# Will this change to a Trainium2 kernel pass its check?

The kernel runs 3 model parts in a row (aimv2, helium, llama1b) on the 8 cores of one Trainium2 chip. It is written with Tile and Bass and kept as a source tree under src/, which a build step joins into one file. The check builds it, runs it in the instruction-level simulator with the race detector on, and compares the outputs with a reference. The source before the change passes.

## The change

~~~diff
--- a/src/common/arena.py
+++ b/src/common/arena.py
@@ -20,12 +20,12 @@
     rows=(0, 1, 2, 3), q=4, k=5, v=6, table=7,
     scores=(0, 1, 2, 3), weights=(4, 7), mix=(5, 6), project=(7, 1, 2, 3),
     gate=(4, 4, 6, 4), up=(5, 5, 7, 5), hidden=(0, 1), down=((6, 7), (2, 3), (2, 3), (2, 3)),
-    fold=(2, 6, 2, 2), out=(2, 3, 0, 3),
+    fold=(2, 6, 2, 0), out=(2, 3, 0, 3),
 )
 HELIUM = SimpleNamespace(
     norm=(1, 0), raw=(6, 6, 4), swapped=(7, 7, 5), scores=((6, 7), (6, 7), (4, 5)), weights=(0, 1), project=(2, 6, 7),
 )
-LLAMA1B = SimpleNamespace(chain=3, qkv=2, past=2, values=2, keys=(4, 5))
+LLAMA1B = SimpleNamespace(chain=3, qkv=2, past=2, values=2, keys=(2, 3, 4, 5))
 class Arena:
     def __init__(self, nc, stack):
         self.nc = nc
--- a/src/helium/loads.py
+++ b/src/helium/loads.py
@@ -8,11 +8,13 @@
         src = k.ins[f"helium_w_{name}"][first : first + 1024, :].rearrange("(k p) c -> p k c", p=P)
         loads.append((w, w[:, :, c : c + n], src))
     return loads
-def load_angles(k, b, after):
+def load_angles(k, b):
     loads = [(raw, raw[:], k.ins[name][:, :].rearrange("(t p) c -> p t c", p=P)) for raw, name in ((b.cosn, "helium_cos"), (b.sinn, "helium_sin"))]
-    k.stream.load("load_angles", loads, after=after)
+    k.stream.load("load_angles", loads)
 def load_front(k, b, after):
-    k.stream.load("load_helium", rows(k, b, 0) + rows(k, b, 1), after=after)
+    low, high = rows(k, b, 0), rows(k, b, 1)
+    k.stream.load("load_helium", low[:1] + high, after=after)
+    k.stream.load("load_helium_kv", low[1:], queue="scalar", after=after)
 def load_back(k, b, after):
     src = k.ins["helium_w_o"][:, :].rearrange("(k p) c -> p k c", p=P)
     k.stream.load("load_helium_o", pieces(b.wo, b.wo[:], src, 8), after=after)
--- a/src/llama1b/cache.py
+++ b/src/llama1b/cache.py
@@ -19,5 +19,5 @@
     lane.over(bank, c.keysT)
 def steps(k, c):
     act, dve = (k.act, k.nc.scalar.copy), (k.dve, k.nc.vector.tensor_copy)
-    return [(turn, c, 2 * i, BANKS[i % 2], *(act, dve)[i % 2]) for i in range(4)]
+    return [(turn, c, 2 * i, BANKS[i], *(act, dve)[i % 2]) for i in range(4)]
 
--- a/src/llama1b/plan.py
+++ b/src/llama1b/plan.py
@@ -16,16 +16,14 @@
     "xs": ([P, 2, SEQS], BF16),
     "ownT": ([SEQS, QUARTERS, P], BF16),
     "mixq": ([P, QUARTERS, HEAD], BF16),
+    "trigr": ([SEQS, 2, 2, 32], F32),
 }
-FRONT = {
+TURN_A = {"turnA": ([SEQS, HEADS + 1, HEAD], F32), "vnew": ([SEQS, HEAD], BF16)}
+TURN_B = {"turnB": ([SEQS, HEADS + 1, HEAD], F32), "knew": ([P, SEQS], BF16)}
+TURNED = {"turned": ([SEQS, HEADS + 1, HEAD], BF16)}
+SPREAD = {
+    "spread": ([P, PAIRS * (ROWS + 8)], BF16),
     "trig": ([SEQS, 2, 2, 32], F32),
-    "trigr": ([SEQS, 2, 2, 32], F32),
-    "turnA": ([SEQS, HEADS + 1, HEAD], F32),
-    "turnB": ([SEQS, HEADS + 1, HEAD], F32),
-    "turned": ([SEQS, HEADS + 1, HEAD], BF16),
-    "spread": ([P, PAIRS * (ROWS + 8)], BF16),
-    "knew": ([P, SEQS], BF16),
-    "vnew": ([SEQS, HEAD], BF16),
 }
 TAIL = {
     "sq": ([P, KT, SEQS], BF16),
@@ -47,9 +45,12 @@
         self.at = {}
         self.lay(CACHE, arena.ENTRY, arena.ENTRY_END)
         self.lay(FRONT_A, arena.TWIN2, arena.TWIN2_END)
-        self.lay(FRONT_B, arena.WEIGHTS1, arena.WEIGHTS1 + 6 * arena.K)
+        self.lay(SPREAD, self.lay(FRONT_B, arena.WEIGHTS1, arena.WEIGHTS1 + 4 * arena.K), arena.WEIGHTS1 + 6 * arena.K)
         self.lay(BACK, arena.RECEIVE, arena.RECEIVE + 8 * arena.K)
         self.lay(EARLY, work_at, arena.WORK2_END)
-        self.lay(FRONT, arena.HIDDEN1, arena.HIDDEN1_END)
+        rows = arena.HIDDEN1
+        self.lay(TURN_A, rows, rows + 1408)
+        self.lay(TURN_B, rows + 2 * 1408, rows + 3 * 1408)
+        self.lay(TURNED, rows + 4 * 1408, rows + 4 * 1408 + 704)
         self.lay(TAIL, self.receive(RECEIVE, receive_at, arena.RECEIVE_END), arena.SLAB)
 
--- a/src/llama1b/scores.py
+++ b/src/llama1b/scores.py
@@ -42,7 +42,7 @@
         nc.tensor.matmul(new[0:ROWS, 0:SEQS], c.spread[:, j * ROWS : (j + 1) * ROWS], c.knew[:], start=j == 0, stop=False)
     c.at["scored new"] = pe.add(nc.tensor.matmul(new[0:ROWS, 0:SEQS], ident[0:ROWS, 0:ROWS], k.consts.own_key[:], start=False, stop=True))
     pe.over(c.spread, c.knew, c.keysT, past, new)
-def weights(k, c):
+def exponents(k, c):
     nc, act, dve = k.nc, k.act, k.dve
     past, new = k.bank[PASTS], k.bank[NEW]
     dve.wait(c.at["scored"])
@@ -54,9 +54,11 @@
     act.wait(n)
     act.add(softmax.exponents(nc, c.weights[:, 0:PAST], past[0:ROWS, :], c.nmax[:, 2:3], c.rsum[:, 0:1]))
     n = act.add(softmax.exponents(nc, c.weights[:, PAST:], new[0:ROWS, 0:SEQS], c.nmax[:, 2:3], c.rsum[:, 1:2]))
-    k.give(n, PASTS, NEW)
+    c.at["powered"] = k.give(n, PASTS, NEW)
     act.over(past, new, c.nmax)
-    dve.wait(n)
+def divide(k, c):
+    nc, dve = k.nc, k.dve
+    dve.wait(c.at["powered"])
     n = dve.add(nc.vector.tensor_tensor(c.rsum[:, 2:3], c.rsum[:, 0:1], c.rsum[:, 1:2], ALU.add))
     dve.wait(n)
     c.at["weighed"] = softmax.divide(k, c.weights[:], c.rsum[:, 2:3], c.rinv[:])
--- a/src/schedule.py
+++ b/src/schedule.py
@@ -45,11 +45,11 @@
     return [
         (a_loads.load_entry, a),
         (consts.first,), CUT,
-        (a_loads.load_index,), (a_loads.load_mlp, a),
+        (a_loads.load_index,), (a_loads.load_mlp, a), (h_loads.load_angles, b),
         (warm, 7, 4), (turn, a, 0), (copy, a, 0, dve), (squares, a, 0), (warm, 7, 3), CUT,
         (gains.turn, 7, 1), CUT,
         (turn, a, 1), (copy, a, 1, dve), (squares, a, 1), (turn, a, 2), (copy, a, 2, dve), (squares, a, 2),
-        (turn, a, 3), (copy, a, 3, dve), (squares, a, 3), (warm, 7, 1), (a_norm.roots, a),
+        (turn, a, 3), (copy, a, 3, dve), (squares, a, 3), (warm, 7, 1), (a_norm.roots, a), (l_loads.load_cache, c, "k", [0], []),
         (a_loads.load_own, a),
         (consts.rest,), (h_weights.constants, b), CUT,
     ]
@@ -74,7 +74,7 @@
         (project, a, 1), (send_x1, a, 1), gain(dve, a.wg, range(3)), (mix, a, 0),
         (project, a, 2), (send_x1, a, 2), (send_mix, a, 0), gain(dve, a.wg, range(3, 8)), gain(act, a.wu, range(2)),
         (project, a, 3), (send_x1, a, 3), gain(dve, a.wu, range(4, 8)), gain(act, a.wu, range(2, 4)), (warm, 4, 6),
-        (sq, a, 1, dve), (h_loads.load_angles, b, [a.x1R[1]]), (h_loads.load_front, b, [a.x1R[1]]),
+        (sq, a, 1, dve), (h_loads.load_front, b, [a.x1R[1]]),
         (up, a, 1, 0), (sums, a, 1), (roots, a, 1), (up, a, 1, 1), (activate, a, 1),
         (up, a, 2, 0), (sq, a, 2, dve), (turn, a, 1), (h_weights.twice, b), (sums, a, 2), (roots, a, 2), (warm, 2, 1),
         (down, a, 1, dve, act), (send_down, a, 1),
@@ -91,26 +91,28 @@
     swap, values, table, rotate, own = h_qkv.swap, h_qkv.values, h_norm.table, h_qkv.rotate, h_project.own_columns
     mix = lambda t: [(h_att.mix, b, t, 0), (h_att.mix, b, t, 1), (h_att.send, b, t)]
     return [
-        (sq, a, b, 0, act), (h_loads.load_back, b, [a.zR[0]]), (l_loads.load_queries, c, [a.zR[0]]), (l_loads.load_cache, c, "k", [0], [a.zR[0]]),
+        (sq, a, b, 0, act), (h_loads.load_back, b, [a.zR[0]]), (l_loads.load_queries, c, [a.zR[0]]),
         (products, a, b, 0, 0), (sums, b, 0), (roots, b, 0), (products, a, b, 0, 1), (rounded, b, 0), (values, b, 0), (swap, b, 0), (table, b, 0),
         (turn, a, 3), (rotate, b, 0), (own, a, b, 0), (warm, 4, 3),
         (scores, b, 0, 0), (scores, b, 0, 1), (fold, a, 2), (send_z, a, 2), (warm, 4, 3), (divide, b, 0, 0), (weights, b, 0, 0, dve), (warm, 4, 1),
         (divide, b, 0, 1), (weights, b, 0, 1, dve), (warm, 4, 1), *mix(0),
-        (down, a, 3, dve, act), (send_down, a, 3), (a_up.squares, a, 0, act), (up, a, 0, 0), (a_up.sums, a, 0), (a_up.roots, a, 0), (a_fold.rows, a, 1),
+        (down, a, 3, dve, act), (send_down, a, 3), (a_up.squares, a, 0, act), (up, a, 0, 0), (a_fold.rows, a, 1),
         (sq, a, b, 1, dve), (products, a, b, 1, 0), (sums, b, 1), (roots, b, 1), (products, a, b, 1, 1), (rounded, b, 1), (values, b, 1),
+        (a_up.sums, a, 0), (a_up.roots, a, 0),
         (h_project.run, b, 0), (l_loads.load_front, c, [b.mixR[0]]), (l_loads.load_cache, c, "k", [1], [b.mixR[0]]),
-        (swap, b, 1), (l_enter.pick, b, c), (l_enter.send, c), (table, b, 1), (rotate, b, 1), (own, a, b, 1), (fold, a, 3), (send_z, a, 3),
-        (up, a, 0, 1), (a_up.activate, a, 0), keys[0], (scores, b, 1, 0), (scores, b, 1, 1), (a_fold.rows, a, 2), (a_fold.rows, a, 3),
-        (turn, a, 0), (divide, b, 1, 0), (divide, b, 1, 1), keys[1], (warm, 3, 2),
+        (swap, b, 1), (l_enter.pick, b, c), (l_enter.send, c), (table, b, 1), (rotate, b, 1), (own, a, b, 1),
+        (scores, b, 1, 0), (scores, b, 1, 1), keys[0], (fold, a, 3), (send_z, a, 3), keys[1], (up, a, 0, 1), (a_fold.rows, a, 2),
         (l_enter.gain, c), (l_loads.load_cache, c, "v", [0, 1], [c.xR]), (l_loads.load_back, c, [c.xR]),
-        (l_qkv.products, c, 0), (l_enter.sums, c), (l_enter.roots, c), (l_qkv.tables, c), (l_qkv.scale_tables, c), (l_qkv.products, c, 1),
-        (l_qkv.rotate, c), (weights, b, 1, 0, act), (weights, b, 1, 1, act), keys[2], keys[3], *mix(1), (outputs.send_first, a, b), (outputs.store_first, a, b),
-        (l_scores.spread, c), (warm, 2, 2), (l_scores.scores, c), (sq, a, b, 2, dve), (l_scores.weights, c),
-        (products, a, b, 2, 0), (sums, b, 2), (products, a, b, 2, 1), (rounded, b, 2), (l_mix.turn, c), (roots, b, 2), (values, b, 2), (swap, b, 2),
-        (l_mix.values, c), (table, b, 2), (rotate, b, 2), (own, a, b, 2), (warm, 6, 1), (l_mix.lift, c), (l_mix.send, c),
+        (divide, b, 1, 0), (divide, b, 1, 1), (l_qkv.products, c, 0), (l_enter.sums, c), (l_enter.roots, c), (a_up.activate, a, 0),
+        (l_qkv.tables, c), (l_qkv.scale_tables, c), (l_qkv.products, c, 1),
+        (l_qkv.rotate, c), (weights, b, 1, 0, act), (weights, b, 1, 1, act), keys[2], keys[3],
+        (l_scores.spread, c), *mix(1), (turn, a, 0), (a_fold.rows, a, 3), (outputs.send_first, a, b), (l_scores.scores, c), (sq, a, b, 2, dve),
+        (l_scores.exponents, c), (products, a, b, 2, 0), (sums, b, 2), (roots, b, 2), (products, a, b, 2, 1), (l_scores.divide, c), (rounded, b, 2),
+        (l_mix.turn, c), (table, b, 2), (swap, b, 2), (values, b, 2),
+        (l_mix.values, c), (rotate, b, 2), (own, a, b, 2), (warm, 6, 2), (l_mix.lift, c), (l_mix.send, c),
         (scores, b, 2, 0), (scores, b, 2, 1), (down, a, 0, dve, act), (send_down, a, 0), (divide, b, 2, 0), (divide, b, 2, 1),
-        (weights, b, 2, 0, dve), (weights, b, 2, 1, act), *mix(2), (l_project.run, b, c), (h_project.run, b, 1), (fold, a, 0), (a_fold.rows, a, 0),
-        (warm, 3, 6), (h_project.run, b, 2),
+        (weights, b, 2, 0, dve), (weights, b, 2, 1, act), *mix(2), (outputs.store_first, a, b), (l_project.run, b, c), (h_project.run, b, 1), (fold, a, 0),
+        (a_fold.rows, a, 0), (warm, 3, 2), (h_project.run, b, 2),
         (outputs.send_last, a, b, c), (outputs.store_last, a, b, c),
     ]
 
~~~

## Review

The diff moves the llama1b tiles turnA, vnew, turnB, knew and turned into slots at arena.HIDDEN1 and puts spread and trig after FRONT_B. Starting from that hunk, which offsets do the names HIDDEN1, WEIGHTS1, ENTRY and TWIN2 have, and which PSUM banks do fold, PASTS and keys share?

~~~text
$ cat -n src/common/arena.py | sed -n '1,70p'
1	from types import SimpleNamespace
2	from src.common.types import BF16, F32, P
3	SLAB = 207 * 1024
4	BANKS = 8
5	K = 1024
6	ENTRY, ENTRY_KEYS, ENTRY_END = 0, 16 * K, 24 * K
7	WEIGHTS1, WEIGHTS1_END = 24 * K, 49 * K
8	WORK1, WORK1_END = 49 * K, 88 * K
9	SOFTMAX1 = WORK1
10	HEADS1 = WORK1 + 8 * K
11	HIDDEN1, HIDDEN1_END = WORK1 + 12 * K, WORK1 + 12 * K + 7040
12	DOWN1 = WORK1_END - 11 * K
13	WEIGHTS2, WEIGHTS2_END = 88 * K, 112 * K
14	TWIN2, TWIN2_END = WEIGHTS2 + 8 * K, WEIGHTS2 + 16 * K
15	WORK2, WORK2_END = 112 * K, 132 * K
16	CONSTS, CONSTS_END = 132 * K, 136 * K
17	RECEIVE, RECEIVE_END = 136 * K, 206 * K
18	assert RECEIVE_END <= SLAB
19	AIMV2 = SimpleNamespace(
20	    rows=(0, 1, 2, 3), q=4, k=5, v=6, table=7,
21	    scores=(0, 1, 2, 3), weights=(4, 7), mix=(5, 6), project=(7, 1, 2, 3),
22	    gate=(4, 4, 6, 4), up=(5, 5, 7, 5), hidden=(0, 1), down=((6, 7), (2, 3), (2, 3), (2, 3)),
23	    fold=(2, 6, 2, 2), out=(2, 3, 0, 3),
24	)
25	HELIUM = SimpleNamespace(
26	    norm=(1, 0), raw=(6, 6, 4), swapped=(7, 7, 5), scores=((6, 7), (6, 7), (4, 5)), weights=(0, 1), project=(2, 6, 7),
27	)
28	LLAMA1B = SimpleNamespace(chain=3, qkv=2, past=2, values=2, keys=(4, 5))
29	class Arena:
30	    def __init__(self, nc, stack):
31	        self.nc = nc
32	        self.slab = stack.enter_context(nc.sbuf_tensor("slab", [P, SLAB // 2], BF16))
33	        self.base = nc.sbuf_base - SLAB
34	        self.bank = [stack.enter_context(nc.psum_tensor(f"bank{i}", [P, 512], F32)) for i in range(BANKS)]
35	        self.used = {}
36	    def place(self, name, shape, dtype, at, end=SLAB):
37	        size = 2 if dtype == BF16 else 4
38	        for n in shape[1:]:
39	            size *= n
40	        assert at % 64 == 0 and at + size <= end, (name, at, size, end)
41	        tensor = self.nc.alloc_sbuf_tensor_at(name, list(shape), dtype, offset=self.base + at)
42	        self.used[name] = (at, at + size)
43	        return tensor, -(-(at + size) // 64) * 64
44	    def lay(self, places, at, end, prefix=""):
45	        out = {}
46	        for name, (shape, dtype) in places.items():
47	            out[name], at = self.place(prefix + name, shape, dtype, at, end)
48	        return out, at
49	def wide(bank):
50	    return bank.bitcast(BF16)
~~~

HIDDEN1 is WORK1 + 12 K and spans 7040 bytes, five strides of 1408; in the diff aimv2 fold 0 stays on bank 2, while fold 3 moves from bank 2 to bank 0. From the diff's llama1b/plan.py hunk: which tiles stand in each list, and do spread, trig and trigr fit?

~~~text
$ cat -n src/llama1b/plan.py | sed -n '1,75p'
1	from src.common import arena
2	from src.common.places import Places, per
3	from src.common.types import BF16, CORES, F32, P
4	from src.llama1b.config import HEAD, HEADS, KT, OUT, PAIRS, PAST, QUARTERS, ROWS, SEQS, TILES
5	CACHE = {
6	    **per(2, "kc", [P, SEQS // 2, TILES, HEAD], BF16),
7	    "vc": ([P, SEQS, TILES, HEAD], BF16),
8	    "keysT": ([P, PAIRS, PAST], BF16),
9	}
10	FRONT_A = {"wq": ([P, KT, HEADS * HEAD], BF16)}
11	FRONT_B = {"wkv": ([P, CORES, 2, 2, HEAD], BF16)}
12	BACK = {"wo": ([P, KT, OUT], BF16)}
13	EARLY = {
14	    "cosn": ([SEQS, 32], BF16),
15	    "sinn": ([SEQS, 32], BF16),
16	    "xs": ([P, 2, SEQS], BF16),
17	    "ownT": ([SEQS, QUARTERS, P], BF16),
18	    "mixq": ([P, QUARTERS, HEAD], BF16),
19	}
20	FRONT = {
21	    "trig": ([SEQS, 2, 2, 32], F32),
22	    "trigr": ([SEQS, 2, 2, 32], F32),
23	    "turnA": ([SEQS, HEADS + 1, HEAD], F32),
24	    "turnB": ([SEQS, HEADS + 1, HEAD], F32),
25	    "turned": ([SEQS, HEADS + 1, HEAD], BF16),
26	    "spread": ([P, PAIRS * (ROWS + 8)], BF16),
27	    "knew": ([P, SEQS], BF16),
28	    "vnew": ([SEQS, HEAD], BF16),
29	}
30	TAIL = {
31	    "sq": ([P, KT, SEQS], BF16),
32	    "xg": ([P, KT, SEQS], BF16),
33	    "weights": ([ROWS, PAST + SEQS], BF16),
34	    "weightsT": ([P, TILES, ROWS], BF16),
35	    "mixs": ([P, 2, SEQS], BF16),
36	    "ys": ([SEQS, OUT], BF16),
37	    "mean": ([SEQS, 1], F32),
38	    "r": ([SEQS, 1], F32),
39	    "nmax": ([ROWS, 3], F32),
40	    "rsum": ([ROWS, 3], F32),
41	    "rinv": ([ROWS, 1], F32),
42	}
43	RECEIVE = {"xR": ([P, CORES, 2, SEQS], BF16), "mixR": ([P, CORES, 2, SEQS], BF16), "yN": ([SEQS, CORES, OUT], BF16)}
44	class Plan(Places):
45	    def __init__(self, arena_, work_at, receive_at):
46	        super().__init__(arena_, "l_")
47	        self.at = {}
48	        self.lay(CACHE, arena.ENTRY, arena.ENTRY_END)
49	        self.lay(FRONT_A, arena.TWIN2, arena.TWIN2_END)
50	        self.lay(FRONT_B, arena.WEIGHTS1, arena.WEIGHTS1 + 6 * arena.K)
51	        self.lay(BACK, arena.RECEIVE, arena.RECEIVE + 8 * arena.K)
52	        self.lay(EARLY, work_at, arena.WORK2_END)
53	        self.lay(FRONT, arena.HIDDEN1, arena.HIDDEN1_END)
54	        self.lay(TAIL, self.receive(RECEIVE, receive_at, arena.RECEIVE_END), arena.SLAB)
~~~

The lists were shown; whether they fit needs HEADS, PAIRS and SEQS. The plan of aimv2 is named a in schedule.py, so who in aimv2's plan lies at HIDDEN1, with which shapes per slot?

~~~text
$ cat -n src/aimv2/plan.py | sed -n '1,75p'
1	from src.aimv2.config import HIDDEN, KT, PARTS, STEP, TILES, TOKENS
2	from src.common import arena
3	from src.common.places import Places, per
4	from src.common.types import BF16, CORES, F32, P
5	ENTRY = {
6	    **per(TILES, "x", [P, KT * P], BF16),
7	    **per(2, "junk", [P, KT * P], BF16),
8	    "diag": ([P, 2, TILES, P], BF16),
9	    "table": ([P, TOKENS], F32),
10	}
11	TURNED = {"hT": ([P, KT, TOKENS], BF16)}
12	SQUARES = per(TILES, "sq", [P, KT, P], BF16)
13	WEIGHTS = {
14	    **per(PARTS, "w1", [P, 2, STEP, P], BF16),
15	    "w1v": ([P, KT, P], BF16),
16	    "wo": ([P, KT, P], BF16),
17	    "wg": ([P, KT, HIDDEN], BF16),
18	    "wu": ([P, KT, HIDDEN], BF16),
19	    "wd": ([P, 3, KT * P], BF16),
20	}
21	SOFTMAX = {**per(TILES, "P", [P, TOKENS], BF16), **per(TILES, "PT", [P, TILES, P], BF16)}
22	HEADS = {
23	    "qT": ([P, TOKENS], BF16),
24	    "kT": ([P, TOKENS], BF16),
25	    "v": ([P, TILES, P], BF16),
26	}
27	ROWS = {
28	    **per(2, "tanh", [P, HIDDEN], F32),
29	    **per(2, "gate", [P, HIDDEN], F32),
30	    **per(2, "hid", [P, HIDDEN], BF16),
31	}
32	WORK = {
33	    "xs": ([P, TILES, P], BF16),
34	    **per(TILES, "mixs", [P, P], BF16),
35	    **per(TILES, "x1f", [P, P], F32),
36	    **per(TILES, "x1s", [P, P], BF16),
37	    **per(TILES, "ys", [P, P], BF16),
38	    **per(TILES, "yn", [P, P], BF16),
39	    "ssq": ([P, TILES], F32),
40	    "r": ([P, TILES], F32),
41	    "high": ([P, TILES], BF16),
42	    "low": ([P, TILES], F32),
43	    **per(TILES, "nmax", [P, 1], F32),
44	    **per(TILES, "rsum", [P, 1], F32),
45	    **per(TILES, "rinv", [P, 1], F32),
46	    **per(TILES, "mean", [P, 1], F32),
47	    **per(TILES, "rh", [P, 1], F32),
48	    **per(TILES, "c", [P, 1], F32),
49	}
50	DOWN = {**per(TILES, "dns", [P, KT, P], BF16), **per(TILES, "hidT", [P, 3, P], BF16)}
51	RECEIVE = {
52	    **per(TILES, "mixR", [P, CORES, P], BF16),
53	    **per(TILES, "x1R", [P, CORES, P], BF16),
54	    **per(TILES, "dnR", [P, CORES, P], BF16),
55	    **per(TILES - 1, "zR", [P, CORES, P], BF16),
56	    **per(TILES, "yN", [P, CORES, P], BF16),
57	}
58	class Plan(Places):
59	    def __init__(self, arena_):
60	        super().__init__(arena_, "a_")
61	        self.at = {}
62	        self.lay(ENTRY, arena.ENTRY, arena.ENTRY_KEYS)
63	        self.lay(TURNED, arena.ENTRY_KEYS, arena.ENTRY_END)
64	        self.lay(SQUARES, arena.ENTRY_KEYS, arena.ENTRY_END)
65	        self.lay(WEIGHTS, arena.WEIGHTS1, arena.WEIGHTS1_END)
66	        self.lay(SOFTMAX, arena.SOFTMAX1, arena.HEADS1)
67	        self.lay(HEADS, arena.HEADS1, arena.HIDDEN1)
68	        self.lay(ROWS, arena.HIDDEN1, arena.HIDDEN1_END)
69	        self.lay(WORK, arena.HIDDEN1_END, arena.DOWN1)
70	        self.lay(DOWN, arena.DOWN1, arena.WORK1_END)
71	        self.receive_end = self.receive(RECEIVE, arena.RECEIVE, arena.RECEIVE_END)
~~~

The sizes of trig, spread and turnA need constants: which values do HEADS, PAIRS, ROWS, SEQS, HEAD, PAST, OUT and KT have, and where do the moved tiles appear in src?

~~~text
$ grep -rnE '^(HEAD|HEADS|PAIRS|ROWS|SEQS|PAST|QUARTERS|TILES|KT|OUT|CORES|P)\b.*=|c\.(trig|trigr|turnA|turnB|turned|knew|vnew|spread)\b' src
src/aimv2/config.py:2:TILES = TOKENS // 128
src/aimv2/config.py:4:KT = WIDTH // 128
src/aimv2/plan.py:22:HEADS = {
src/aimv2/plan.py:27:ROWS = {
src/common/types.py:8:P = 128
src/common/types.py:9:CORES = 8
src/llama1b/mix.py:29:        nc.tensor.matmul(mix[:, block(g)], c.ownT[:, g, :], c.vnew[:], start=g == 0, stop=False)
src/llama1b/mix.py:37:    pe.over(c.vnew, c.ownT, c.weightsT, c.vc)
src/llama1b/config.py:1:SEQS, WIDTH, HEAD, HEADS, PAST = 16, 2048, 64, 4, 512
src/llama1b/config.py:2:KT = 16
src/llama1b/config.py:3:TILES = PAST // 128
src/llama1b/config.py:4:PAIRS = SEQS // 2
src/llama1b/config.py:5:QUARTERS = 4
src/llama1b/config.py:7:ROWS = SEQS * HEADS
src/llama1b/config.py:8:OUT = 256
src/llama1b/scores.py:14:            inst = nc.tensor.transpose(out[s * HEAD : (s + 1) * HEAD, h, :], c.turned[:, h, :], ident[0:SEQS, 0:SEQS])
src/llama1b/scores.py:16:    pe.over(c.turned)
src/llama1b/scores.py:17:    matrix = c.spread[:].rearrange("p (j c) -> p j c", j=PAIRS)
src/llama1b/scores.py:26:            done.append(lane.add(nc.scalar.copy(c.knew[rows, :], out[rows, HEADS, :])))
src/llama1b/scores.py:29:            done.append(lane.add(nc.vector.tensor_copy(c.knew[rows, :], out[rows, HEADS, :])))
src/llama1b/scores.py:30:        lane.over(bank, c.spread, c.knew)
src/llama1b/scores.py:39:        inst = nc.tensor.matmul(past[0:ROWS, :], c.spread[:, j * ROWS : (j + 1) * ROWS], c.keysT[:, j, :], **one)
src/llama1b/scores.py:42:        nc.tensor.matmul(new[0:ROWS, 0:SEQS], c.spread[:, j * ROWS : (j + 1) * ROWS], c.knew[:], start=j == 0, stop=False)
src/llama1b/scores.py:44:    pe.over(c.spread, c.knew, c.keysT, past, new)
src/llama1b/qkv.py:10:        pool.add(g.tensor_copy(c.trig[:, 0, i, :], c.cosn[:]))
src/llama1b/qkv.py:11:        n = pool.add(g.tensor_scalar(c.trig[:, 1, i, :], c.sinn[:], sign, None, ALU.mult))
src/llama1b/qkv.py:14:    k.give(pool.add(g.memset(c.spread[:], 0.0)), "llama tables")
src/llama1b/qkv.py:15:    pool.over(c.cosn, c.sinn, c.trig, c.spread, c.ownT)
src/llama1b/qkv.py:18:    c.at["trigr"] = k.act.add(k.nc.scalar.activation(c.trigr[:], c.trig[:], ACT.Copy, scale=c.r[:]))
src/llama1b/qkv.py:19:    k.act.over(c.r, c.trig, c.trigr)
src/llama1b/qkv.py:33:    cos = c.trigr[:, 0, :, :].unsqueeze(1).to_broadcast([SEQS, N, 2, 32])
src/llama1b/qkv.py:34:    turnA, turnB = (x[:].rearrange("b h (s e) -> b h s e", s=2) for x in (c.turnA, c.turnB))
src/llama1b/qkv.py:38:        sin = c.trigr[:, 1, s, :].unsqueeze(1).to_broadcast([SEQS, N, 32])
src/llama1b/qkv.py:41:    c.at["rotated"] = dve.add(nc.vector.tensor_tensor(c.turned[:], c.turnA[:], c.turnB[:], ALU.add))
src/llama1b/qkv.py:42:    n = dve.add(nc.vector.tensor_scalar(c.vnew[:], bank[:, N * HEAD : COLUMNS], c.r[:], None, ALU.mult))
src/llama1b/qkv.py:44:    dve.over(k.bank[BANK], c.r, c.trigr, c.vnew, c.turnA, c.turnB, c.turned)
src/helium/config.py:2:TILES = TOKENS // 128
src/helium/config.py:3:KT = 8
src/helium/config.py:4:OUT = 256
~~~

The a.ROWS list at HIDDEN1 holds tanh0, tanh1, gate0, gate1, hid0, hid1. If HIDDEN is 352, turnA lands on tanh0, turnB on gate0 and turned on hid0. Those lines also showed SEQS 16, HEADS 4. The diff keeps up, activate and turn of tile 0: which slot does each use, and what is awaited?

~~~text
$ cat -n src/aimv2/mlp_up.py | sed -n '1,75p'
1	from src.aimv2.config import EPS, GAIN_M, HID, HIDDEN, KT, STAT, turn_of
2	from src.common import matmul, norms
3	from src.common.arena import AIMV2, wide
4	from src.common.types import ACT, ALU, P
5	GATE, UP, TURN = AIMV2.gate, AIMV2.up, AIMV2.hidden
6	def gains(k, p, lane, w, tiles):
7	    for i in tiles:
8	        g = k.consts.gains1[:, GAIN_M + i : GAIN_M + i + 1]
9	        if lane is k.act:
10	            n = lane.add(k.nc.scalar.activation(w[:, i, :], w[:, i, :], ACT.Copy, scale=g))
11	        else:
12	            n = lane.add(lane.engine.tensor_scalar(w[:, i, :], w[:, i, :], g, None, ALU.mult))
13	        p.at["gained", id(w), i] = n
14	    lane.over(w)
15	def squares(k, p, t, lane):
16	    p.at["squared", t] = norms.square(k, lane, p.sq[t][:], p.x1R[t][:])
17	    lane.over(p.x1R[t], p.sq[t])
18	def products(k, p, t, part):
19	    nc, i = k.nc, turn_of(t) % 2
20	    gate, up = k.bank[GATE[t]], k.bank[UP[t]]
21	    if part == 0:
22	        k.take(k.pe, GATE[t], UP[t])
23	    for j in range(part * KT // 2, (part + 1) * KT // 2):
24	        one = dict(start=j == 0, stop=j == KT - 1)
25	        k.pe.wait(p.at.get(("gained", id(p.wg), j)), p.at.get(("gained", id(p.wu), j)))
26	        nc.tensor.matmul(gate[:, 0:HIDDEN], p.x1R[t][:, j, :], p.wg[:, j, :], **one)
27	        inst = nc.tensor.matmul(up[:, 0:HIDDEN], p.x1R[t][:, j, :], p.wu[:, j, :], **one)
28	    p.at["multiplied", t] = k.pe.add(inst)
29	    k.pe.over(p.x1R[t], p.wg, p.wu, gate, up)
30	def sums(k, p, t):
31	    p.at["summed", t] = norms.sums(k, TURN[turn_of(t) % 2], p.sq[t], STAT, p.at["squared", t])
32	def roots(k, p, t):
33	    n = norms.root(k, TURN[turn_of(t) % 2], p.mean[t], p.rh[t], 4 * EPS, p.at["summed", t])
34	    p.at["rooted", t] = n
35	    k.dve.wait(n)
36	    p.at["halved", t] = k.dve.add(k.nc.vector.scalar_tensor_tensor(p.c[t][:], p.rh[t][:], 2.0, p.rh[t][:], ALU.mult, ALU.mult))
37	    k.dve.over(p.rh[t], p.c[t])
38	def activate(k, p, t):
39	    nc, i = k.nc, turn_of(t) % 2
40	    gate, up = k.bank[GATE[t]], k.bank[UP[t]]
41	    k.take(k.act, ("tanh", i))
42	    k.act.wait(p.at["multiplied", t], p.at["rooted", t])
43	    n = k.act.add(nc.scalar.activation(p.tanh[i][:], gate[:, 0:HIDDEN], ACT.Tanh, scale=p.rh[t][:]))
44	    k.act.over(p.rh[t])
45	    k.take(k.dve, ("gate", i), ("hid", i))
46	    k.dve.wait(n)
47	    n = k.dve.add(nc.vector.scalar_tensor_tensor(p.gate[i][:], p.tanh[i][:], 1.0, gate[:, 0:HIDDEN], ALU.add, ALU.mult))
48	    k.give(n, GATE[t], ("tanh", i))
49	    k.dve.over(gate, p.tanh[i])
50	    k.dve.wait(n, p.at["halved", t])
51	    n = k.dve.add(nc.vector.scalar_tensor_tensor(p.hid[i][:], up[:, 0:HIDDEN], p.c[t][:], p.gate[i][:], ALU.mult, ALU.mult))
52	    p.at["hidden", t] = k.give(n, UP[t], ("gate", i))
53	    k.dve.over(up, p.gate[i], p.c[t], p.hid[i])
54	def turn(k, p, t):
55	    nc, i = k.nc, turn_of(t) % 2
56	    bank = k.bank[TURN[i]]
57	    out = wide(bank)[:, 0 : 3 * P].rearrange("p (j c) -> p j c", j=3)
58	    k.take(k.pe, TURN[i])
59	    k.pe.wait(p.at["hidden", t])
60	    n = k.pe.add(matmul.turn_blocks(nc, out, p.hid[i], k.consts.ident, HID))
61	    k.give(n, ("hid", i))
62	    k.pe.over(p.hid[i])
63	    k.act.wait(n)
64	    k.act.add(nc.scalar.copy(p.hidT[t][:, 0:2, :], out[:, 0:2, :]))
65	    p.at["turned", t] = k.give(k.act.add(nc.scalar.copy(p.hidT[t][0:96, 2, :], out[0:96, 2, :])), TURN[i])
66	    k.act.over(bank, p.hidT[t])
~~~

The slot question for tile 0 is still open. The diff nests self.lay(FRONT_B) as an offset and class Plan inherits Places: does Places.lay return an end offset?

~~~text
$ cat -n src/common/places.py | sed -n '1,60p'
1	def per(n, name, shape, dtype):
2	    return {f"{name}{i}": (shape, dtype) for i in range(n)}
3	class Places:
4	    def __init__(self, arena_, prefix):
5	        self.arena, self.prefix = arena_, prefix
6	    def lay(self, places, at, end):
7	        tensors, at = self.arena.lay(places, at, end, self.prefix)
8	        for name, tensor in tensors.items():
9	            if name[-1].isdigit():
10	                self.__dict__.setdefault(name[:-1], []).append(tensor)
11	            else:
12	                self.__dict__[name] = tensor
13	        return at
14	    def receive(self, places, at, end):
15	        before = set(map(id, self.all_tensors()))
16	        at = self.lay(places, at, end)
17	        self.received = [t for t in self.all_tensors() if id(t) not in before]
18	        return at
19	    def all_tensors(self):
20	        out = []
21	        for name, value in self.__dict__.items():
22	            if name not in ("arena", "prefix", "received"):
23	                out += value if isinstance(value, list) else [value] if hasattr(value, "dtype") else []
24	        return out
~~~

The grep showed spread and trig written in src/llama1b/qkv.py and trig scaled at line 18: what does the pool wait for before writing them?

~~~text
$ cat -n src/llama1b/qkv.py | sed -n '1,60p'
1	from src.common import matmul
2	from src.common.arena import LLAMA1B
3	from src.common.types import ACT, ALU
4	from src.llama1b.config import COLUMNS, HEAD, HEADS, KT, SEQS
5	BANK = LLAMA1B.qkv
6	N = HEADS + 1
7	def tables(k, c):
8	    g, pool = k.nc.gpsimd, k.pool
9	    for i, sign in enumerate((-1.0, 1.0)):
10	        pool.add(g.tensor_copy(c.trig[:, 0, i, :], c.cosn[:]))
11	        n = pool.add(g.tensor_scalar(c.trig[:, 1, i, :], c.sinn[:], sign, None, ALU.mult))
12	    c.at["trig"] = n
13	    pool.add(g.memset(c.ownT[:], 0.0))
14	    k.give(pool.add(g.memset(c.spread[:], 0.0)), "llama tables")
15	    pool.over(c.cosn, c.sinn, c.trig, c.spread, c.ownT)
16	def scale_tables(k, c):
17	    k.act.wait(c.at["rooted"], c.at["trig"])
18	    c.at["trigr"] = k.act.add(k.nc.scalar.activation(c.trigr[:], c.trig[:], ACT.Copy, scale=c.r[:]))
19	    k.act.over(c.r, c.trig, c.trigr)
20	def products(k, c, part):
21	    nc, bank, q = k.nc, k.bank[BANK][0:SEQS, :], HEADS * HEAD
22	    if part == 0:
23	        k.take(k.pe, BANK)
24	        k.pe.wait(c.at["gained"])
25	    for i in range(part * KT // 2, (part + 1) * KT // 2):
26	        nc.tensor.matmul(bank[:, 0:q], c.xg[:, i, :], c.wq[:, i, :], start=i == 0, stop=False)
27	        inst = nc.tensor.matmul(bank[:, q:COLUMNS], c.xg[:, i, :], c.wkv[:, i // 2, :, i % 2, :], start=False, stop=i == KT - 1)
28	    c.at["multiplied"] = k.pe.add(inst)
29	    k.pe.over(c.xg, c.wq, c.wkv, k.bank[BANK])
30	def rotate(k, c):
31	    nc, dve, bank = k.nc, k.dve, k.bank[BANK][0:SEQS, :]
32	    heads = bank[:, 0 : N * HEAD].rearrange("b (h s e) -> b h s e", h=N, s=2)
33	    cos = c.trigr[:, 0, :, :].unsqueeze(1).to_broadcast([SEQS, N, 2, 32])
34	    turnA, turnB = (x[:].rearrange("b h (s e) -> b h s e", s=2) for x in (c.turnA, c.turnB))
35	    dve.wait(c.at["multiplied"], c.at["trigr"])
36	    dve.add(nc.vector.tensor_tensor(turnA, heads, cos, ALU.mult))
37	    for s in range(2):
38	        sin = c.trigr[:, 1, s, :].unsqueeze(1).to_broadcast([SEQS, N, 32])
39	        n = dve.add(nc.vector.tensor_tensor(turnB[:, :, s, :], heads[:, :, 1 - s, :], sin, ALU.mult))
40	    dve.wait(n)
41	    c.at["rotated"] = dve.add(nc.vector.tensor_tensor(c.turned[:], c.turnA[:], c.turnB[:], ALU.add))
42	    n = dve.add(nc.vector.tensor_scalar(c.vnew[:], bank[:, N * HEAD : COLUMNS], c.r[:], None, ALU.mult))
43	    c.at["vnew"] = k.give(n, BANK)
44	    dve.over(k.bank[BANK], c.r, c.trigr, c.vnew, c.turnA, c.turnB, c.turned)
~~~

Those lines showed: tile t uses slot turn_of(t) % 2, Places.lay returns its end offset, and llama tables writes trig, ownT and spread without an explicit wait. Open hazards: tile 0 on slot 1, w1v under spread, kc over x, trigr in EARLY, banks 0 and 2 to 5, and the queues. What does turn_of return, and where are over, take, give and load defined, and who else lies at these arena names?

~~~text
$ grep -rnE 'def (turn_of|over|take|give|wait|add|load|load_cache|place)\b|ORDER|arena\.(ENTRY|WEIGHTS1|WORK2|HIDDEN1|TWIN2|WEIGHTS2)|HELIUM\b|^(TOKENS|HIDDEN|PARTS|STEP|WIDTH)\b|TOKENS,.*=|order *=' src
src/aimv2/config.py:1:TOKENS, WIDTH, HEAD, HIDDEN = 512, 1024, 128, 352
src/aimv2/config.py:3:ORDER = (1, 2, 3, 0)
src/aimv2/config.py:5:PARTS, STEP = 2, 4
src/aimv2/config.py:11:def turn_of(t):
src/aimv2/config.py:12:    return ORDER.index(t)
src/aimv2/plan.py:62:        self.lay(ENTRY, arena.ENTRY, arena.ENTRY_KEYS)
src/aimv2/plan.py:63:        self.lay(TURNED, arena.ENTRY_KEYS, arena.ENTRY_END)
src/aimv2/plan.py:64:        self.lay(SQUARES, arena.ENTRY_KEYS, arena.ENTRY_END)
src/aimv2/plan.py:65:        self.lay(WEIGHTS, arena.WEIGHTS1, arena.WEIGHTS1_END)
src/aimv2/plan.py:67:        self.lay(HEADS, arena.HEADS1, arena.HIDDEN1)
src/aimv2/plan.py:68:        self.lay(ROWS, arena.HIDDEN1, arena.HIDDEN1_END)
src/aimv2/plan.py:69:        self.lay(WORK, arena.HIDDEN1_END, arena.DOWN1)
src/common/arena.py:25:HELIUM = SimpleNamespace(
src/common/arena.py:36:    def place(self, name, shape, dtype, at, end=SLAB):
src/common/gains.py:8:PARTS, STEP, PAIRS = 2, 4, 8
src/common/gains.py:11:        self.entry, _ = arena_.place("gain_entry", [PARTS, STEP * P], BF16, arena.HIDDEN1, arena.HIDDEN1_END)
src/common/core.py:15:    def take(self, lane, *names):
src/common/core.py:24:    def give(self, mark, *names):
src/common/stream.py:9:    def load(self, name, loads, queue="sync", after=()):
src/common/lanes.py:20:    def add(self, inst):
src/common/lanes.py:24:    def wait(self, *marks):
src/common/lanes.py:31:    def over(self, *tensors):
src/build.py:158:def load(name):
src/build.py:181:    def place(name):
src/llama1b/plan.py:48:        self.lay(CACHE, arena.ENTRY, arena.ENTRY_END)
src/llama1b/plan.py:49:        self.lay(FRONT_A, arena.TWIN2, arena.TWIN2_END)
src/llama1b/plan.py:50:        self.lay(FRONT_B, arena.WEIGHTS1, arena.WEIGHTS1 + 6 * arena.K)
src/llama1b/plan.py:52:        self.lay(EARLY, work_at, arena.WORK2_END)
src/llama1b/plan.py:53:        self.lay(FRONT, arena.HIDDEN1, arena.HIDDEN1_END)
src/llama1b/loads.py:4:def load_cache(k, c, which, halves, after):
src/helium/norm.py:2:from src.common.arena import HELIUM
src/helium/norm.py:12:    b.at["summed", t] = n = norms.sums(k, HELIUM.norm[t % 2], b.sq[t % 2], STAT, b.at["squared", t])
src/helium/norm.py:16:    n = norms.root(k, HELIUM.norm[t % 2], b.mean[t], b.r[t], EPS, b.at["summed", t])
src/helium/norm.py:23:    number = HELIUM.norm[t % 2]
src/helium/config.py:1:TOKENS, HEAD, HEADS = 384, 128, 2
src/helium/project.py:2:from src.common.arena import HELIUM
src/helium/project.py:9:    nc, number = k.nc, HELIUM.project[t]
src/helium/plan.py:43:        self.lay(WEIGHTS, arena.WEIGHTS2, arena.WEIGHTS2_END)
src/helium/plan.py:44:        self.work_end = self.lay({**WORK, **KEYS}, arena.WORK2, arena.WORK2_END)
src/helium/plan.py:46:        self.lay(SQUARES, arena.HEADS1, arena.HIDDEN1)
(47 lines in all)
~~~

ORDER is (1, 2, 3, 0), so turn_of(0) is 3 and tile 0 uses tanh1, gate1 and hid1, apart from turnA, turnB and turned. The grep pointed to src/helium/plan.py lines 43 to 46: does anything in helium lie on the new spread, and how much room remains for trigr before WORK2_END?

~~~text
$ cat -n src/helium/plan.py | sed -n '1,60p'
1	from src.common import arena
2	from src.common.places import Places, per
3	from src.common.types import BF16, CORES, F32, P
4	from src.helium.config import COLUMNS, HEADS, KT, OUT, OUT_KT, TILES
5	WEIGHTS = {
6	    "wqkv": ([P, KT, COLUMNS], BF16),
7	    "wtwin": ([P, KT, COLUMNS], BF16),
8	    "wo": ([P, OUT_KT, OUT], BF16),
9	}
10	WORK = {
11	    "cosn": ([P, TILES, 64], BF16),
12	    "sinn": ([P, TILES, 64], BF16),
13	    "twice": ([P, 2, TILES, 64, 2], BF16),
14	    "angles": ([P, 2, TILES * P], BF16),
15	    "onesf": ([P, P], F32),
16	    "qkT": ([P, HEADS + 1, TILES * P], BF16),
17	    "v": ([P, TILES, P], BF16),
18	    **per(TILES, "zown", [P, 2, P], BF16),
19	    **per(TILES, "diag", [P, P], F32),
20	    **per(2, "qkb", [P, 3 * P], BF16),
21	    **per(TILES, "mixs", [P, HEADS, P], BF16),
22	    **per(TILES, "ys", [P, OUT], BF16),
23	    **per(TILES, "mean", [P, 1], F32),
24	    **per(TILES, "r", [P, 1], F32),
25	    **per(TILES, "rq", [P, 1], F32),
26	    **per(TILES * HEADS, "shift", [P, 1], F32),
27	    **per(TILES * HEADS, "nmax", [P, 1], F32),
28	    **per(TILES * HEADS, "rsum", [P, 1], F32),
29	    **per(TILES * HEADS, "rinv", [P, 1], F32),
30	}
31	SOFTMAX = {**per(3, "P", [P, TILES * P], BF16), **per(3, "PT", [P, TILES, P], BF16)}
32	SQUARES = per(2, "sq", [P, KT, P], BF16)
33	ROTARY = {"turnA": ([P, 3, P], F32), "turnB": ([P, 3, P], F32)}
34	KEYS = {"turnK": ([P, P], F32)}
35	RECEIVE = {
36	    **per(TILES, "mixR", [P, CORES, HEADS, P], BF16),
37	    **per(TILES, "yN", [P, CORES, OUT], BF16),
38	}
39	class Plan(Places):
40	    def __init__(self, arena_, receive_at):
41	        super().__init__(arena_, "h_")
42	        self.at = {}
43	        self.lay(WEIGHTS, arena.WEIGHTS2, arena.WEIGHTS2_END)
44	        self.work_end = self.lay({**WORK, **KEYS}, arena.WORK2, arena.WORK2_END)
45	        self.lay(ROTARY, self.lay(SOFTMAX, arena.SOFTMAX1, arena.HEADS1), arena.HEADS1)
46	        self.lay(SQUARES, arena.HEADS1, arena.HIDDEN1)
47	        self.receive_end = self.receive(RECEIVE, receive_at, arena.RECEIVE_END)
~~~

The diff adds queue scalar to load_front and moves the load of kc0 up behind a_norm.roots, with an empty after list; the grep named core.py, stream.py and lanes.py in src/common. What does load do?

~~~text
$ grep -rnE '^ {4,}[a-z].*(self|nc|after|queue|mark|wait|sem)' src/common/stream.py
4:    def __init__(self, tc):
5:        self.tc, self.nc = tc, tc.nc
6:        self.ring = [tc.alloc_semaphore(f"load{i}") for i in range(RING)]
9:    def load(self, name, loads, queue="sync", after=()):
10:        done, count, engine, window = {}, {}, getattr(self.nc, queue), WINDOW
11:        with self.tc.tile_critical(name=name, done=done):
12:            if after:
13:                engine.keepalive_nop([engine.lower_ap(t[:]) for t in after])
14:                done[self.ring[self.next % RING], 16] = [t[:] for t in after]
15:            listed = {(self.next + j) % RING for j in range(len(loads))}
17:                i, behind = self.next % RING, (self.next - window) % RING
19:                    engine.wait_ge(self.ring[behind], count.get(behind, 0 if behind in listed else self.total[behind]))
23:                engine.dma_start(dst, src).then_inc(self.ring[i], 16)
24:                done.setdefault((self.ring[i], count[i]), []).append(tensor[:])
~~~

WORK and KEYS in helium take 17728 of 20480 bytes; EARLY takes 1728 plus 512 for trigr, so 2752 suffice, and no helium list lies on WEIGHTS1 plus 4 K. The stream lines showed a ring of semaphores with a window. How do a load on queue scalar and the next sync load order their increments on that ring?

~~~text
$ cat -n src/common/stream.py | sed -n '1,40p'
1	RING = 12
2	WINDOW = 0
3	class Stream:
4	    def __init__(self, tc):
5	        self.tc, self.nc = tc, tc.nc
6	        self.ring = [tc.alloc_semaphore(f"load{i}") for i in range(RING)]
7	        self.total = [0] * RING
8	        self.next = 0
9	    def load(self, name, loads, queue="sync", after=()):
10	        done, count, engine, window = {}, {}, getattr(self.nc, queue), WINDOW
11	        with self.tc.tile_critical(name=name, done=done):
12	            if after:
13	                engine.keepalive_nop([engine.lower_ap(t[:]) for t in after])
14	                done[self.ring[self.next % RING], 16] = [t[:] for t in after]
15	            listed = {(self.next + j) % RING for j in range(len(loads))}
16	            for tensor, dst, src in loads:
17	                i, behind = self.next % RING, (self.next - window) % RING
18	                if window:
19	                    engine.wait_ge(self.ring[behind], count.get(behind, 0 if behind in listed else self.total[behind]))
20	                self.next += 1
21	                count[i] = count.get(i, 0) + 16
22	                self.total[i] += 16
23	                engine.dma_start(dst, src).then_inc(self.ring[i], 16)
24	                done.setdefault((self.ring[i], count[i]), []).append(tensor[:])
25	def pieces(tensor, dst, src, step):
26	    n = dst.shape[1]
27	    return [(tensor, dst[:, i : min(i + step, n)], src[:, i : min(i + step, n)]) for i in range(0, n, step)]
~~~

WINDOW is 0, so the Stream.load body issues no wait between a load and the one 12 places later on the same semaphore; load_helium_kv now joins that ring from the scalar queue. Which loads stand 12 places before and after its entries, counting the load lists and the calls of schedule.py, and who else uses another queue?

~~~text
$ grep -rnE 'stream\.load\(|queue=|pieces\(|loads *(=|\+=|\.append|\.extend)|_loads\.load_|consts\.(first|rest)|\(w, w\[|for (name|w|t|i|h|half|c|first|n|x|part).* in .*\(.*(b\.|c\.|p\.|w|half)|def rows|ins\[' src
src/aimv2/fold.py:16:def rows(k, p, t):
src/aimv2/loads.py:5:    ins, x = k.ins, k.ins["aimv2_x"]
src/aimv2/loads.py:7:    source = lambda name, a: ins[name][512 * a : 512 * a + 512, :].rearrange("(p b) c -> p b c", b=STEP)
src/aimv2/loads.py:10:    k.stream.load("load_gains", [gains.load_entry(k), *gains.loads(k, k.gains.first, gains.FIRST)], queue="scalar")
src/aimv2/loads.py:11:    k.stream.load("load_entry", rows + weights)
src/aimv2/loads.py:16:    own = k.ins["aimv2_x"][:, ds(k.pid * P, P)].rearrange("(t p) c -> p t c", p=P)
src/aimv2/loads.py:19:    ins, down = k.ins, k.ins["aimv2_w_down"]
src/aimv2/loads.py:20:    k.stream.load("load_mlp", [
src/aimv2/loads.py:21:        (p.wo, p.wo[:], ins["aimv2_w_o"][:, :].rearrange("(k p) c -> p k c", p=P)),
src/aimv2/loads.py:22:        (p.wg, p.wg[:], ins["aimv2_w_gate"][:, :].rearrange("(k p) c -> p k c", p=P)),
src/aimv2/loads.py:23:        (p.wu, p.wu[:], ins["aimv2_w_up"][:, :].rearrange("(k p) c -> p k c", p=P)),
src/outputs.py:2:def rows(a, t):
src/schedule.py:46:        (a_loads.load_entry, a),
src/schedule.py:47:        (consts.first,), CUT,
src/schedule.py:48:        (a_loads.load_index,), (a_loads.load_mlp, a),
src/schedule.py:53:        (a_loads.load_own, a),
src/schedule.py:54:        (consts.rest,), (h_weights.constants, b), CUT,
src/schedule.py:77:        (sq, a, 1, dve), (h_loads.load_angles, b, [a.x1R[1]]), (h_loads.load_front, b, [a.x1R[1]]),
src/schedule.py:94:        (sq, a, b, 0, act), (h_loads.load_back, b, [a.zR[0]]), (l_loads.load_queries, c, [a.zR[0]]), (l_loads.load_cache, c, "k", [0], [a.zR[0]]),
src/schedule.py:101:        (h_project.run, b, 0), (l_loads.load_front, c, [b.mixR[0]]), (l_loads.load_cache, c, "k", [1], [b.mixR[0]]),
src/schedule.py:105:        (l_enter.gain, c), (l_loads.load_cache, c, "v", [0, 1], [c.xR]), (l_loads.load_back, c, [c.xR]),
src/common/gains.py:16:    return (k.gains.entry, k.gains.entry[:], k.ins[ENTRY][:].rearrange("(a f) -> a f", a=PARTS))
src/common/gains.py:18:    return (k.gains.third, k.gains.third[:], k.ins[THIRD][:].rearrange("(r f) -> r f", r=PAIRS))
src/common/gains.py:22:        out.append((raw, raw[row : row + n, :], k.ins[name][:].rearrange("(k p) -> k p", p=P)))
src/common/stream.py:9:    def load(self, name, loads, queue="sync", after=()):
src/common/stream.py:25:def pieces(tensor, dst, src, step):
src/build.py:127:            for x in (*n.bases, *n.keywords, *n.decorator_list):
src/llama1b/loads.py:5:    src = k.ins[{"k": "llama1b_k_past", "v": "llama1b_v_past"}[which]][:, 0, :, :].rearrange("b (p t) e -> p b t e", p=P)
src/llama1b/loads.py:7:    both = [(c.kc[i], c.kc[i][:], src[:, i * n : (i + 1) * n]) for i in range(2)] if which == "k" else pieces(c.vc, c.vc[:], src, n)
src/llama1b/loads.py:8:    k.stream.load("load_cache", [both[i] for i in halves], after=after)
src/llama1b/loads.py:12:    k.stream.load("load_llama1b", [(c.wq, c.wq[:].rearrange("p (r j) c -> p r (j c)", j=2), pairs(k.ins["llama1b_w_q"][:, :]))], after=after)
src/llama1b/loads.py:15:    loads = [(c.wkv, c.wkv[:, :, i, :, :].rearrange("p r j c -> p r (j c)"), pairs(ins[f"llama1b_w_{name}"][:, :])) for i, name in enumerate("kv")]
src/llama1b/loads.py:17:        loads.append((raw, raw[:], ins[f"llama1b_{name}"][0:1, :].to_broadcast([SEQS, 32])))
src/llama1b/loads.py:18:    k.stream.load("load_llama1b", loads, after=after)
src/llama1b/loads.py:20:    src = k.ins["llama1b_w_o"][:, :].rearrange("(k p) c -> p k c", p=P)
src/llama1b/loads.py:21:    k.stream.load("load_llama1b_o", pieces(c.wo, c.wo[:], src, 8), after=after)
src/llama1b/qkv.py:34:    turnA, turnB = (x[:].rearrange("b h (s e) -> b h s e", s=2) for x in (c.turnA, c.turnB))
src/helium/weights.py:21:    for i, raw in enumerate((b.cosn, b.sinn)):
src/helium/loads.py:4:def rows(k, b, half):
src/helium/loads.py:6:    loads = []
(47 lines in all)
~~~

The listing and the diff showed kc0 as one load, vc and the wo tiles of helium and llama1b in pieces, and load_gains already on the scalar queue in front of load_entry on the same ring. They did not show the full count of loads, so which loads stand 12 apart stays open. The fold, scores and core.take bodies were not read either. Does the changed kernel pass the check?

## Verdict

1. The change moves llama1b tiles, loads kc0 and the angles earlier, puts two helium loads on the scalar queue, and changes banks and order.
2. Weightiest for memory: turnA, turnB and turned now lie at HIDDEN1 plus 0, 2816 and 5632, on tanh0, gate0 and hid0 (aimv2/plan.py 27-31). Tile 0 is activated and turned around l_qkv.rotate. ORDER (1, 2, 3, 0) makes turn_of(0) 3, so mlp_up.py 38-66 uses tanh1, gate1 and hid1 at 1408, 4224 and 6336. These bytes are disjoint. Closed.
3. spread (1152 bytes) and trig (512) follow the 4096 bytes of wkv and end at 5760 of 6144, over w1v. helium/plan.py places nothing there. Closed for space; the order of the pool write after the last w1v read is left to Tile and was not read.
4. trigr: 17728 + 1728 + 512 = 19968 of 20480 bytes. Closed.
5. kc0 over x0 and x1: the load is emitted after squares of tile 3; likely ordered by Tile, later readers were not searched. Open.
6. Banks: take and give surround the uses read in mlp_up.py and qkv.py; fold 3 on bank 0 and keys on 2 to 5 were not opened. Open, likely harmless.
7. Stream ring: RING 12, WINDOW 0, so reuse has no wait in stream.py. kc0 and the scalar loads could meet reused semaphores. Open and the greatest remaining risk. The old source already mixes scalar and sync on it, which closes nothing, but a pass is judged likelier.

Forecast: passes.

## The check

~~~text
tile_stack_aimv2_helium_llama1b.py: 45 modules, 1640 lines
Relative error of output 0 in the simulator: 3.684e-03
Relative error of output 1 in the simulator: 6.046e-03
Relative error of output 2 in the simulator: 7.651e-03
1 passed
~~~

## What the pass rests on

The run passed. The safety seems to rest on tile 0 using slot 1 while turned lies on hid0. Most functions of src/aimv2/mlp_up.py end in over; what does over record in src/common/lanes.py, and does it guard overlapping bytes?

~~~text
$ cat -n src/common/lanes.py | sed -n '1,60p'
1	from contextlib import contextmanager
2	from dataclasses import dataclass
3	@dataclass(frozen=True)
4	class Mark:
5	    lane: "Lane"
6	    section: int
7	    n: int
8	def flat(marks):
9	    for m in marks:
10	        if isinstance(m, tuple):
11	            yield from flat(m)
12	        elif m is not None:
13	            yield m
14	class Lane:
15	    def __init__(self, tc, engine, name):
16	        self.engine, self.sem = engine, tc.alloc_semaphore(name)
17	        self.n, self.section, self.done = 0, 0, None
18	    def begin(self, section, done):
19	        self.n, self.section, self.done = 0, section, done
20	    def add(self, inst):
21	        inst.then_inc(self.sem, 1)
22	        self.n += 1
23	        return Mark(self, self.section, self.n)
24	    def wait(self, *marks):
25	        last = {}
26	        for m in flat(marks):
27	            if m.section == self.section and m.n > last.get(m.lane.sem.num, m).n - 1:
28	                last[m.lane.sem.num] = m
29	        for m in last.values():
30	            self.engine.wait_ge(m.lane.sem, m.n)
31	    def over(self, *tensors):
32	        self.done.setdefault((self.sem, self.n), []).extend(t[:] for t in tensors)
33	class Lanes:
34	    def __init__(self, tc):
35	        nc = tc.nc
36	        self.tc, self.sections = tc, 0
37	        self.touched = {}
38	        self.pe = Lane(tc, nc.tensor, "pe")
39	        self.act = Lane(tc, nc.scalar, "act")
40	        self.dve = Lane(tc, nc.vector, "dve")
41	        self.pool = Lane(tc, nc.gpsimd, "pool")
42	        self.all = (self.pe, self.act, self.dve, self.pool)
43	    @contextmanager
44	    def section(self, name):
45	        self.sections += 1
46	        self.touched.clear()
47	        done = {}
48	        for lane in self.all:
49	            lane.begin(self.sections, done)
50	        with self.tc.tile_critical(name=name, done=done):
51	            yield
52	            for lane in self.all:
53	                if lane.n:
54	                    lane.over(*self.touched.values())
~~~

The diff keeps activate of tile 0 before l_qkv.rotate and moves turn of tile 0 from before it to after it; how does the changed schedule order these?

~~~text
$ cat -n src/schedule.py | sed -n '86,145p'
86	def helium(k, a, b, c):
87	    act, dve = k.act, k.dve
88	    scores, divide, weights, keys = h_att.scores, h_att.divide, h_att.weights, l_cache.steps(k, c)
89	    up, turn, down, send_down, fold, send_z = a_up.products, a_up.turn, a_down.run, a_down.send, a_fold.run, a_fold.send
90	    sq, products, sums, roots, rounded = h_norm.squares, h_qkv.products, h_norm.sums, h_norm.roots, h_qkv.rounded
91	    swap, values, table, rotate, own = h_qkv.swap, h_qkv.values, h_norm.table, h_qkv.rotate, h_project.own_columns
92	    mix = lambda t: [(h_att.mix, b, t, 0), (h_att.mix, b, t, 1), (h_att.send, b, t)]
93	    return [
94	        (sq, a, b, 0, act), (h_loads.load_back, b, [a.zR[0]]), (l_loads.load_queries, c, [a.zR[0]]),
95	        (products, a, b, 0, 0), (sums, b, 0), (roots, b, 0), (products, a, b, 0, 1), (rounded, b, 0), (values, b, 0), (swap, b, 0), (table, b, 0),
96	        (turn, a, 3), (rotate, b, 0), (own, a, b, 0), (warm, 4, 3),
97	        (scores, b, 0, 0), (scores, b, 0, 1), (fold, a, 2), (send_z, a, 2), (warm, 4, 3), (divide, b, 0, 0), (weights, b, 0, 0, dve), (warm, 4, 1),
98	        (divide, b, 0, 1), (weights, b, 0, 1, dve), (warm, 4, 1), *mix(0),
99	        (down, a, 3, dve, act), (send_down, a, 3), (a_up.squares, a, 0, act), (up, a, 0, 0), (a_fold.rows, a, 1),
100	        (sq, a, b, 1, dve), (products, a, b, 1, 0), (sums, b, 1), (roots, b, 1), (products, a, b, 1, 1), (rounded, b, 1), (values, b, 1),
101	        (a_up.sums, a, 0), (a_up.roots, a, 0),
102	        (h_project.run, b, 0), (l_loads.load_front, c, [b.mixR[0]]), (l_loads.load_cache, c, "k", [1], [b.mixR[0]]),
103	        (swap, b, 1), (l_enter.pick, b, c), (l_enter.send, c), (table, b, 1), (rotate, b, 1), (own, a, b, 1),
104	        (scores, b, 1, 0), (scores, b, 1, 1), keys[0], (fold, a, 3), (send_z, a, 3), keys[1], (up, a, 0, 1), (a_fold.rows, a, 2),
105	        (l_enter.gain, c), (l_loads.load_cache, c, "v", [0, 1], [c.xR]), (l_loads.load_back, c, [c.xR]),
106	        (divide, b, 1, 0), (divide, b, 1, 1), (l_qkv.products, c, 0), (l_enter.sums, c), (l_enter.roots, c), (a_up.activate, a, 0),
107	        (l_qkv.tables, c), (l_qkv.scale_tables, c), (l_qkv.products, c, 1),
108	        (l_qkv.rotate, c), (weights, b, 1, 0, act), (weights, b, 1, 1, act), keys[2], keys[3],
109	        (l_scores.spread, c), *mix(1), (turn, a, 0), (a_fold.rows, a, 3), (outputs.send_first, a, b), (l_scores.scores, c), (sq, a, b, 2, dve),
110	        (l_scores.exponents, c), (products, a, b, 2, 0), (sums, b, 2), (roots, b, 2), (products, a, b, 2, 1), (l_scores.divide, c), (rounded, b, 2),
111	        (l_mix.turn, c), (table, b, 2), (swap, b, 2), (values, b, 2),
112	        (l_mix.values, c), (rotate, b, 2), (own, a, b, 2), (warm, 6, 2), (l_mix.lift, c), (l_mix.send, c),
113	        (scores, b, 2, 0), (scores, b, 2, 1), (down, a, 0, dve, act), (send_down, a, 0), (divide, b, 2, 0), (divide, b, 2, 1),
114	        (weights, b, 2, 0, dve), (weights, b, 2, 1, act), *mix(2), (outputs.store_first, a, b), (l_project.run, b, c), (h_project.run, b, 1), (fold, a, 0),
115	        (a_fold.rows, a, 0), (warm, 3, 2), (h_project.run, b, 2),
116	        (outputs.send_last, a, b, c), (outputs.store_last, a, b, c),
117	    ]
~~~

Lane.over only collects tensors for the section and gives no order by itself in those lines; line 108 of the schedule rotates before line 109 turns tile 0, so hid1 must outlive the write of turned. What happens when turned is placed on hid1 instead of hid0?

The choice of slot 0 guards hid1. ORDER gives tile 0 slot 1; activate (schedule.py line 106) writes hid1 at HIDDEN1 plus 6336 and turn (line 109) reads it on the tensor engine, after l_qkv.rotate (line 108) has written turned. Moving turned from 5632 to 6336 makes it overwrite hid1 while it is still needed. The memory still fits, so the build should place it, and turn of tile 0 should then read bytes last written through turned.

~~~diff
--- a/src/llama1b/plan.py
+++ b/src/llama1b/plan.py
@@ -51,6 +51,6 @@
         rows = arena.HIDDEN1
         self.lay(TURN_A, rows, rows + 1408)
         self.lay(TURN_B, rows + 2 * 1408, rows + 3 * 1408)
-        self.lay(TURNED, rows + 4 * 1408, rows + 4 * 1408 + 704)
+        self.lay(TURNED, rows + 4 * 1408 + 704, rows + 5 * 1408)
         self.lay(TAIL, self.receive(RECEIVE, receive_at, arena.RECEIVE_END), arena.SLAB)
 
~~~

Bad read: the simulator should stop at the tensor engine's read of hid1 in aimv2/mlp_up.py turn for tile 0, likely with a message that the bytes conflict with turned of llama1b.

~~~text
tile_stack_aimv2_helium_llama1b.py: 45 modules, 1640 lines
Relative error of output 0 in the simulator: 1.969e-01
Relative error of output 1 in the simulator: 6.046e-03
Relative error of output 2 in the simulator: 7.651e-03
E   AssertionError: relative error 1.968633e-01 > 2e-2 in output 0
E   assert 0.19686325409537736 < 0.02
1 failed
~~~

## Why

In src/llama1b/plan.py the changed kernel places turned on hid0, at HIDDEN1 plus 5632. ORDER in src/aimv2/config.py gives tile 0 slot 1, so activate writes hid1, at plus 6336, and turn of tile 0, now listed after l_qkv.rotate, reads it. With turned moved onto hid1, output 0 had a relative error of 1.969e-01, while outputs 1 and 2 kept their values. This bears out the placement; the runs do not isolate the banks, the early kc0 load or the scalar queue.

The verdict, passes, was right. The try slipped in forecasting a stop at a bad read: the run completed, and the comparison of output 0 failed.

Where turned lay on bytes whose aimv2 tile had no read left, the kernel passed; where it lay on hid1 before turn of tile 0, output 0 was wrong.

Read before the verdict: src/common/arena.py:1-70, src/llama1b/plan.py:1-75, src/aimv2/plan.py:1-75, src/aimv2/mlp_up.py:1-75, src/common/places.py:1-60, src/llama1b/qkv.py:1-60, src/helium/plan.py:1-60, src/common/stream.py:1-40.
